# Will this change to a Trainium2 kernel pass its check?

The kernel runs 4 model parts in a row (aimv2, gmlpb, mamba370, rnnt) on the 8 cores of one Trainium2 chip. It is written with Tile and Bass and kept as a source tree under src/, which a build step joins into one file. The check builds it, runs it in the instruction-level simulator with the race detector on, and compares the outputs with a reference. The source before the change passes.

## The change

~~~diff
--- a/src/aimv2/attention.py
+++ b/src/aimv2/attention.py
@@ -69,7 +69,6 @@
         permute(k, range(4))
         k.dve.hold(nc.gpsimd, norm.freed[TILES - 1])
         own = own_rows(k, own_lane)
-        k.pool.hold(nc.gpsimd, k.pool(nc.gpsimd.memset(k["h0"][:], 0.0)))
         rows = vectors.load(k, vector_lane)
         attend.weights(0, 0, lambda j: scores.step(1, 1))
         for b in range(3):
--- a/src/common/consts.py
+++ b/src/common/consts.py
@@ -1,11 +1,10 @@
 from src.common.arena import CONST
-from src.common.dims import ALU, BF16, F32, SEQ, STEPS
+from src.common.dims import ALU, BF16, F32
 PLAN = {
     "ident": (CONST, [128, 128], BF16),
     "ones": (CONST + 256, [128, 128], BF16),
     "causal": (CONST + 512, [128, 128], BF16),
     "identf": (CONST + 768, [128, 128], F32),
-    "sel": (CONST + 1280, [128, STEPS, 32], BF16),
     "eps": (CONST + 2944, [128, 1], F32),
     "fold": (CONST + 2976, [128, 128], F32),
     "fold4": (CONST + 4672, [128, 128], F32),
@@ -43,9 +42,4 @@
     _diagonals(k, "fold4", 0.25, 32)
     _causal(k, "causal")
     _causal(k, "causalf")
-    t, g = k["sel"], k.nc.gpsimd
-    k.pool.hold(g, k.pool(g.memset(t[:], 0.0)))
-    for base in (0, -64):
-        k.pool.hold(g, k.pool(g.affine_select(out=t[:, :, 0:SEQ], in_=t[:, :, 0:SEQ], compare_op=ALU.not_equal, fill=1.0, base=base,
-                                              pattern=[[-SEQ, STEPS], [-1, SEQ]], channel_multiplier=1)))
 
--- a/src/common/vectors.py
+++ b/src/common/vectors.py
@@ -1,18 +1,18 @@
 import concourse.bass as bass
 from src.common.arena import CONST
-from src.common.dims import BF16, F32
+from src.common.dims import BF16, F32, SEQ
 from src.common.pe import flip, flip_out
-FIRST = {"gmlpb_g_a0": 0, "gmlpb_b_a0": 4, "mamba370_g_a": 8, "mamba370_g_o": 16, "taps": 32, "rnnt_g_m": 48, "rnnt_b_m": 52, "rnnt_b_mup": 56}
-ROWS = 72
+FIRST = {"gmlpb_g_a0": 0, "gmlpb_b_a0": 4, "mamba370_g_a": 8, "mamba370_g_o": 16, "taps": 32, "rnnt_g_m": 48, "rnnt_b_m": 52, "rnnt_b_mup": 56, "rnnt_b_in": 72}
+ROWS = 84
 PLAN = {
     "rows": (CONST + 3488, [ROWS, 128], BF16),
-    "cols": (CONST + 3744, [128, ROWS], F32),
+    "cols": (CONST + 1280, [128, ROWS], F32),
     "urows": (CONST + 4032, [16, 96], BF16),
     "ucols": (CONST + 4224, [96, 16], F32),
     "skip": (CONST + 4288, [128, 2], BF16),
     "hdt": (CONST + 4320, [128, 2, 4], BF16),
     "hf": (CONST + 4352, [128, 4], F32),
-    "h0": (CONST + 4384, [128, 128], BF16),
+    "h0": (CONST + 1664, [SEQ, 512], BF16),
     "ghalf": (CONST + 4640, [128, 4], F32),
 }
 def column(k, name, n):
@@ -34,8 +34,7 @@
         lane.dma(start(out=out, in_=ins["mamba370_skip"][h:h + 1].partition_broadcast(64), allow_slow_non_contiguous=True))
     for i, n in enumerate(("dt_bias", "a_log")):
         lane.dma(start(out=k["hdt"][:, i, :], in_=ins[f"mamba370_{n}"].partition_broadcast(128)))
-    for g in range(4):
-        lane.dma(start(out=k["h0"][32 * g:32 * g + 6, :], in_=ins["rnnt_h0"][:, 128 * g:128 * g + 128]))
+    lane.dma(start(out=k["h0"][:], in_=ins["rnnt_h0"]))
     return lane.n
 def turn(k, banks):
     view, c = flip(k, banks[0], k["rows"], ROWS, 1)
--- a/src/mamba370/sequence.py
+++ b/src/mamba370/sequence.py
@@ -65,7 +65,7 @@
         mix.join(3)
         mix.product(3, vd)
         end = mix.finish(1, nc.vector, k.dve)
-        finished(k, ["rrow", "bo", "bmd"], (k.io[0], rows))
+        finished(k, ["bo", "bmd"], (k.io[0], rows))
         finished(k, "send5_0", (k.pool, first))
         finished(k, "send5_1", (k.dve, end))
         first_out(k, 1, k.bank[7])
--- a/src/rnnt/drive.py
+++ b/src/rnnt/drive.py
@@ -1,30 +1,22 @@
-from src.common.dims import A
+from src.common.dims import A, ALU
 from src.common.pe import flip, flip_out, mm
+from src.common.vectors import column
+GATES = (("r", 0, 3), ("n", 2, 5), ("z", 1, 7))
 def drive(k, ready):
-    nc, pe, act, dve = k.nc, k.pe, k.act, k.dve
-    xT, out = k["rxT"], k["drive"]
+    nc, pe, dve, xT = k.nc, k.pe, k.dve, k["rxT"]
     dve.hold(nc.tensor, ready)
-    view, c = flip(k, k.bank[7], k["y2"][0:A, 0:512], A, 4)
+    view, c = flip(k, k.bank[2], k["y2"][0:A, 0:512], A, 4)
     dve.hold(nc.tensor, flip_out(k, xT[:], view, c))
     k.stream.ready(nc.tensor, "rin0", "rin1")
-    for bank, at in ((2, 0), (3, 1)):
-        gates = ((0, 0), (2, 64)) if at == 0 else ((1, 0),)
-        for kt in range(5):
-            for gate, row in gates:
-                ps = k.bank[bank][row:row + A, :]
-                if kt < 4:
-                    last = mm(k, ps, xT[:, kt, :], k[f"rin{kt // 2}"][:, kt % 2, gate, :], kt == 0)
-                else:
-                    last = mm(k, ps, k["ones"][0:1, 0:A], k["rrow"][:, 512 * gate:512 * gate + 512], False, True)
-        c = pe(last)
-        pe.hold(nc.scalar, c)
-        if at == 0:
-            act(nc.scalar.copy(out[0:A, 0, :], k.bank[2][0:A, :]))
-            pe.hold(nc.vector, c)
-            dve(nc.vector.tensor_copy(out[64:64 + A, 0, :], k.bank[2][64:64 + A, :]))
-        else:
-            act(nc.scalar.copy(out[0:A, 1, :], k.bank[3][0:A, :]))
+    bias, done = column(k, "rnnt_b_in", 12), {}
+    for name, gate, bank in GATES:
+        out = k.bank[bank][:, 0:4 * A].rearrange("p (t a) -> p t a", t=4)
+        for t in range(4):
+            for kt in range(4):
+                last = mm(k, out[:, t], k[f"rin{kt // 2}"][:, kt % 2, gate, 128 * t:128 * t + 128], xT[:, kt, :], kt == 0, kt == 3)
+        pe.hold(nc.vector, pe(last))
+        done[name] = dve(nc.vector.tensor_tensor(k[f"drive_{name}"][:], out, bias[:, 4 * gate:4 * gate + 4].unsqueeze(2).to_broadcast([128, 4, A]), ALU.add))
     for h in range(2):
-        k.stream.release(f"rin{h}", pe, c)
-    return [(dve, dve.n), (act, act.n)]
+        k.stream.release(f"rin{h}", pe, pe.n)
+    return done
 
--- a/src/rnnt/last.py
+++ b/src/rnnt/last.py
@@ -1,10 +1,10 @@
 from src.aimv2.down import rest_out
 from src.common.dims import LN_EXP, SIGMOID
-from src.common.pe import Feed, warm
+from src.common.pe import Feed
 from src.common.section import behind, finished, section
 from src.mamba370 import own
+from src.rnnt import loop
 from src.rnnt.drive import drive
-from src.rnnt.loop import loop
 from src.rnnt.mlp import mlp, residual, statistics
 def last(k):
     nc = k.nc
@@ -12,32 +12,32 @@
         nc.scalar.preload_act_table_set(LN_EXP)
         gained, squared = own.gains_out(k)
         k.dve.hold(nc.gpsimd, gained[1])
-        nc.gpsimd.memset(k["trC"][:], 0.0)
-        padded = k.pool(nc.gpsimd.memset(k["hT2"][:], 0.0))
+        padded = k.pool(nc.gpsimd.memset(k["trC"][:], 0.0))
+        state = loop.first(k, k.bank[5])
         first = Feed(own.w_out(k, 0, gained, lambda: k.act.hold(nc.vector, scale), k.bank[2]))
         first.take(8)
         scale = own.sums(k, squared[1], k.bank[1])
         nc.scalar.preload_act_table_set(SIGMOID)
         first.drain()
         ready = k.dve.n
-        ready = drive(k, ready)
+        loop.early(k, state)
+        driven = drive(k, ready)
         k.pool.hold(nc.vector, padded)
         k.stream.issue("rup0")
         k.stream.issue("rdn0")
         half = []
-        rest = Feed(own.w_out(k, 1, gained, lambda: None, k.bank[1]))
-        def between(i, place):
-            if i == 6 and place:
+        rest = Feed(own.w_out(k, 1, gained, lambda: None, k.bank[3]))
+        def between(i):
+            if i == 7:
                 half.append(residual(k, 0, k.dve.n))
-            elif rest.take() < 1:
+            elif not rest.take(2):
                 k.stream.issue("rdn1")
-                warm(k, k.bank[3], 1)
         def after(i):
-            if i == 7:
+            if i == 8:
                 statistics(k, 0, half[0])
-            if i == 0:
+            if i == 1:
                 rest_out(k, k.bank[0])
-        end = loop(k, ready, between, after)
+        end = loop.loop(k, driven, between, after)
         nc.scalar.preload_act_table_set(LN_EXP)
         end = mlp(k, end)
         finished(k, "y3", (k.dve, end))
--- a/src/rnnt/loads.py
+++ b/src/rnnt/loads.py
@@ -17,7 +17,6 @@
 DENSE += [(f"rdn{h}", [128, 8, 512], _plain("rnnt_w_mdown", 0, 512, 1024 * h, 1024 * h + 1024)) for h in range(2)]
 def biases(k, lane):
     start = k.nc.sync.dma_start
-    lane.dma(start(out=k["rrow"][:], in_=k.ins["rnnt_b_in"].unsqueeze(0)))
     for t, name in (("bo", "rnnt_b_o"), ("bmd", "rnnt_b_mdown")):
         for j in range(4):
             lane.dma(start(out=k[t][32 * j:32 * j + 32, :], in_=k.ins[name][128 * j:128 * j + 128].partition_broadcast(32)))
--- a/src/rnnt/loop.py
+++ b/src/rnnt/loop.py
@@ -1,77 +1,71 @@
-from src.common.dims import A, ACT, ALU, SEQ, STEPS
-from src.common.pe import mm
-R, N, Z, TURN = 4, 5, 2, 6
+from src.common.dims import ACT, ALU, SEQ, STEPS
+from src.common.pe import flip, mm
+R, N, Z = 4, 1, 6
 BACK = ((R, 1), (N, 0), (Z, 2))
-DRIVE = {R: (0, 0, 0), N: (64, 0, 128), Z: (0, 1, 0)}
-def turn(k, slot, *terms):
-    nc, pe, dve = k.nc, k.pe, k.dve
-    six = k["ident"][:].rearrange("p (g b) -> p g b", g=4)[:, :, 0:SEQ]
-    out = k.bank[TURN][:, 0:4 * SEQ].rearrange("p (g b) -> p g b", g=4)
-    for i, (term, ready) in enumerate(terms):
-        dve.hold(nc.tensor, ready)
-        last = mm(k, out, term, six, i == 0, i == len(terms) - 1)
-    pe.hold(nc.vector, pe(last))
-    c = dve(nc.vector.tensor_copy(k["hT2"][:, slot % 2, :, 0:SEQ], out))
-    if slot:
-        dve(nc.vector.tensor_copy(k["trC"][:, :, SEQ * (slot - 1):SEQ * slot], out))
-    return c
-def drive_part(k, i, bank, lane, c):
-    row, gate, lo = DRIVE[bank]
-    lane.hold(k.nc.tensor, c)
-    for g in range(4):
-        mm(k, k.bank[bank][32 * g:32 * g + 32, lo:lo + 128], k["sel"][row:row + A, i, :], k["drive"][row:row + A, gate, 128 * g:128 * g + 128], True)
-def loop(k, ready, between, after):
+def _sums(bank):
+    return bank[:, 0:4 * SEQ].rearrange("p (t b) -> p t b", t=4)
+def _slot(t, i):
+    return t[:, :, SEQ * i:SEQ * i + SEQ]
+def _back(k, bank, gate, state, fresh):
+    out = _sums(k.bank[bank])
+    for t in range(4):
+        for kt in range(4):
+            last = mm(k, out[:, t], k[f"rback{kt // 2}"][:, kt % 2, gate, 128 * t:128 * t + 128], state[:, kt, :], fresh and kt == 0, kt == 3)
+    return k.pe(last)
+def _drive(k, bank, name, i, start=True):
+    return mm(k, _sums(k.bank[bank]), k["ident"][:], _slot(k[f"drive_{name}"], i), start)
+def first(k, bank):
+    nc, dve = k.nc, k.dve
+    view, c = flip(k, bank, k["h0"][:], SEQ, 4)
+    k.pe.hold(nc.vector, c)
+    dve(nc.vector.tensor_copy(k["h0T"][:], view))
+    return dve(nc.vector.tensor_copy(k["state0"][:], view))
+def early(k, ready):
+    k.dve.hold(k.nc.tensor, ready)
+    k.stream.ready(k.nc.tensor, "rback0", "rback1")
+    return {bank: _back(k, bank, gate, k["h0T"], True) for bank, gate in BACK if bank != N}
+def loop(k, driven, between, after):
     nc, pe, act, dve = k.nc, k.pe, k.act, k.dve
-    state = [k["state0"], k["state1"]]
-    rg, zg, ng, rn, rn2, zh, omz, nt, zhb, ntb = (k[n] for n in ("rg", "zg", "ng", "rn", "rn2", "zh", "omz", "nt", "zhb", "ntb"))
-    first = dve(nc.vector.tensor_copy(state[0][:], k["h0"][:]))
-    flipped = turn(k, 0, (k["h0"][:], first))
-    for lane, c in ready:
-        lane.hold(nc.tensor, c)
-    k.stream.ready(nc.tensor, "rback0", "rback1")
-    for bank in (R, N, Z):
-        drive_part(k, 0, bank, dve, 0)
+    rg, zg, ng, rn, rn2, gap, part = (k[n] for n in ("rg", "zg", "ng", "rn", "rn2", "gap", "part"))
+    read, moved = {}, 0
     for i in range(STEPS):
-        old, new = state[i % 2], state[1 - i % 2]
-        dve.hold(nc.tensor, flipped)
+        old, new = k[f"state{i % 2}"], k[f"state{1 - i % 2}"]
+        state = _slot(k["trC"], i - 1) if i else k["h0T"]
         done = {}
         for bank, gate in BACK:
-            for kt in range(4):
-                for g in range(4):
-                    w = k[f"rback{kt // 2}"][:, kt % 2, gate, 128 * g:128 * g + 128]
-                    last = mm(k, k.bank[bank][32 * g:32 * g + 32, 0:128], k["hT2"][:, i % 2, kt, :], w, False, kt == 3)
-            done[bank] = pe(last)
+            name = {R: "r", Z: "z"}.get(bank)
+            if name and i:
+                act.hold(nc.tensor, read[bank])
+                _drive(k, bank, name, i)
+            dve.hold(nc.tensor, moved)
+            if name and not i:
+                dve.hold(nc.tensor, driven[name])
+                done[bank] = pe(_drive(k, bank, name, 0, False))
+            else:
+                done[bank] = _back(k, bank, gate, state, not name)
         pe.hold(nc.scalar, done[R])
-        r_read = act(nc.scalar.activation(rg[:], k.bank[R][:, 0:128], ACT.Sigmoid))
+        read[R] = act(nc.scalar.activation(rg[:], _sums(k.bank[R]), ACT.Sigmoid))
+        act.hold(nc.vector, read[R])
+        pe.hold(nc.vector, done[N])
+        dve(nc.vector.tensor_tensor(rn[:], rg[:], _sums(k.bank[N]), ALU.mult))
+        dve.hold(nc.vector)
+        c = dve(nc.vector.tensor_tensor(rn2[:], rn[:], _slot(k["drive_n"], i), ALU.add))
+        dve.hold(nc.scalar, c)
+        c = act(nc.scalar.activation(ng[:], rn2[:], ACT.Tanh))
         pe.hold(nc.scalar, done[Z])
-        z_ready = act(nc.scalar.activation(zg[:], k.bank[Z][:, 0:128], ACT.Sigmoid))
-        z_read = act(nc.scalar.activation(omz[:], k.bank[Z][:, 0:128], ACT.Sigmoid, scale=-1.0))
-        act.hold(nc.vector, r_read)
-        pe.hold(nc.vector, done[N])
-        dve(nc.vector.tensor_tensor(rn[:], rg[:], k.bank[N][:, 0:128], ALU.mult))
+        read[Z] = act(nc.scalar.activation(zg[:], _sums(k.bank[Z]), ACT.Sigmoid))
+        act.hold(nc.vector, c)
+        dve(nc.vector.tensor_tensor(gap[:], old[:], ng[:], ALU.subtract))
+        act.hold(nc.vector, read[Z])
         dve.hold(nc.vector)
-        n_read = dve(nc.vector.tensor_tensor(rn2[:], rn[:], k.bank[N][:, 128:256], ALU.add))
-        dve.hold(nc.scalar, n_read)
-        act(nc.scalar.activation(ng[:], rn2[:], ACT.Tanh))
-        act.hold(nc.vector, z_ready)
-        kept = dve(nc.vector.tensor_tensor(zhb[:], zg[:], old[:], ALU.mult))
-        dve(nc.vector.tensor_tensor(zh[:], zg[:], old[:], ALU.mult))
-        act.hold(nc.vector)
-        added = dve(nc.vector.tensor_tensor(ntb[:], ng[:], omz[:], ALU.mult))
-        dve(nc.vector.tensor_tensor(nt[:], ng[:], omz[:], ALU.mult))
+        dve(nc.vector.tensor_tensor(part[:], zg[:], gap[:], ALU.mult))
+        dve.hold(nc.vector)
+        moved = dve(nc.vector.tensor_tensor(_slot(k["trC"], i), ng[:], part[:], ALU.add))
         if i + 1 < STEPS:
-            drive_part(k, i + 1, R, act, r_read)
-        between(i, 0)
-        if i + 1 < STEPS:
-            drive_part(k, i + 1, N, dve, n_read)
-            drive_part(k, i + 1, Z, act, z_read)
-        between(i, 1)
-        flipped = turn(k, i + 1, (zhb[:], kept), (ntb[:], added))
-        if i + 1 < STEPS:
-            dve.hold(nc.vector, added + 1)
-            dve(nc.vector.tensor_tensor(new[:], nt[:], zh[:], ALU.add))
+            dve(nc.vector.tensor_tensor(new[:], ng[:], part[:], ALU.add))
+        between(i)
         after(i)
     for h in range(2):
         k.stream.release(f"rback{h}", pe, pe.n)
-    return dve.n
+    return moved
 
--- a/src/rnnt/plan.py
+++ b/src/rnnt/plan.py
@@ -1,17 +1,13 @@
 from src.common.arena import EXTRA
 from src.common.arena import WORK as W
-from src.common.dims import A, BF16, F32
-from src.rnnt.config import DIM, GATES
+from src.common.dims import A, BF16, F32, SEQ
 PLAN = {
-    "rrow": (EXTRA + 1024, [1, GATES], BF16),
     "rxT": (W + 41760, [128, 4, A], BF16),
-    "drive": (W + 42272, [128, 2, DIM], BF16),
-    "hT2": (W + 45344, [128, 2, 4, 32], BF16),
-    "zhb": (W + 45856, [128, 128], BF16),
-    "ntb": (W + 46112, [128, 128], BF16),
-    "state0": (W + 48160, [128, 128], F32),
-    "state1": (W + 48672, [128, 128], F32),
-    **{n: (W + 49440 + 512 * i, [128, 128], F32) for i, n in enumerate(("rg", "zg", "ng", "rn", "rn2", "zh", "omz", "nt"))},
+    "drive_r": (W + 42272, [128, 4, A], BF16),
+    "drive_z": (W + 42752, [128, 4, A], BF16),
+    "drive_n": (W + 43232, [128, 4, A], F32),
+    "h0T": (W + 44192, [128, 4, SEQ], BF16),
+    **{n: (W + 44256 + 96 * i, [128, 4, SEQ], F32) for i, n in enumerate(("state0", "state1", "rg", "zg", "ng", "rn", "rn2", "gap", "part"))},
     "trC": (W + 53536, [128, 4, 64], BF16),
     "bo": (EXTRA + 4096, [128, 128], BF16),
     "bmd": (EXTRA + 4352, [128, 128], BF16),
~~~

## Review

The diff rebuilds drive and loop on mm, flip and flip_out from src/common/pe.py, keeps Feed in last.py, and calls mm with new start and stop arguments on slices of one bank. What do mm and flip in src/common/pe.py pass to the tensor engine for start, stop and ordering, and what does Feed.take return?

~~~text
$ cat -n src/common/pe.py | sed -n '1,70p'
1	from src.common.dims import ALU, BF16
2	def mm(k, out, lhsT, rhs, start, stop=False):
3	    return k.nc.tensor.matmul(out, lhsT, rhs, start=start, stop=stop, skip_group_check=True)
4	def flip(k, bank, src, n, tiles, width=128):
5	    step = 1024 // tiles
6	    ps = bank[:].bitcast(BF16).rearrange("p (t n) -> p t n", n=step)
7	    for t in range(tiles):
8	        last = k.nc.tensor.transpose(ps[0:width, t, 0:n], src[:, width * t:width * t + width], k["ident"][0:n, 0:n])
9	    return ps[0:width, :, 0:n], k.pe(last)
10	def flip_out(k, out, view, count, cols=None):
11	    k.pe.hold(k.nc.vector, count)
12	    if cols is None:
13	        return k.dve(k.nc.vector.tensor_copy(out, view))
14	    tiles = view.shape[1]
15	    for t in range(tiles):
16	        c = k.dve(k.nc.vector.tensor_scalar(out[:, t, :], view[:, t, :], cols[:, t:t + 1], cols[:, tiles + t:tiles + t + 1], ALU.mult, ALU.add))
17	    return c
18	class Feed:
19	    def __init__(self, *pieces):
20	        self.queue = list(pieces)
21	    def add(self, *pieces):
22	        self.queue += pieces
23	    def take(self, n=1):
24	        for i in range(n):
25	            while self.queue:
26	                try:
27	                    next(self.queue[0])
28	                    break
29	                except StopIteration:
30	                    self.queue.pop(0)
31	            else:
32	                return i
33	        return n
34	    def drain(self):
35	        while self.take():
36	            pass
37	def warm(k, bank, n, columns=512):
38	    for _ in range(n):
39	        last = k.nc.tensor.matmul(bank[:, 0:columns], k["ones"][:], k["ones"][:, 0:1].to_broadcast([128, columns]), start=True, stop=True)
40	    return k.pe(last)
~~~

In src/common/pe.py, mm hands start and stop through unchanged with skip_group_check=True, and Feed.take returns how many steps it took through its queued pieces. In the diff, early starts four column groups in one bank and step 0 then adds drive with start False. Which lines in docs state what start does to the rest of a PSUM bank?

~~~text
$ grep -rnE 'start=|pending|zero.?region|accumulat' docs
(library or docs, not printed)
~~~

The lines docs/trainium-docs/engines/06-advanced-details.md:154-155 and memories/02-psum.md:13 say that start clears written marks, not data, over the bank for the quadrants it writes, and that an unmarked column is overwritten. The four starts of early could so unmark groups 0 to 2 before drive. Which lines in lib/concourse show whether the simulator does the same?

~~~text
$ grep -rnE 'has_written|zero_region|zero region|skip_group_check' lib/concourse
(library or docs, not printed)
~~~

The docs grep pointed to docs/trainium-docs/memories/02-psum.md:13 for the extent that a start clears, which decides whether the adds of step 0 in the new loop meet marked or unmarked columns. What do lines 5 to 64 of that page say about a second start in the same bank followed by an add?

~~~text
$ cat -n docs/trainium-docs/memories/02-psum.md | sed -n '5,64p'
(library or docs, not printed)
~~~

Docs lines 13-14 of memories/02-psum.md answer that one start unmarks its whole bank per quadrant; the lib/concourse hits name no simulator rule, left open. New tiles reach W+45120 (44256 + 9 x 96) where the old drive ended at W+44320 (42272 + 2048). Which src lines place neighbours there, or use h0, sel, rrow or the removed names?

~~~text
$ grep -rnE 'W \+ (3[5-9]|4[0-9])[0-9]{3}|\bh0\b|"sel"|rrow|"hT2"|rnnt_b_in|"trC"|^(CONST|WORK|EXTRA)|\bA = |STEPS =|SEQ =|STEPS, |"cols"' src
src/aimv2/project.py:25:    x0, x1, h0, h1 = k["x1_0"], k["x1_1"], k["h2_0"], k["h2_1"]
src/aimv2/project.py:29:        act(nc.scalar.activation(h0[:, cols], x0[:, cols], ACT.Square, scale=1 / 32, accum_out=st[0:ABC, n:n + 1]))
src/aimv2/project.py:36:    scaled = [dve(nc.vector.scalar_tensor_tensor(h0[:, 512 * n:512 * n + 512], x0[:, 512 * n:512 * n + 512], st[0:ABC, 3:4], k["gm_0"][:, 512 * n:512 * n + 512],
src/aimv2/project.py:46:        view, c = flip(k, k.bank[6 + n], h0[:, 512 * n:512 * n + 512], ABC, 4)
src/aimv2/plan.py:16:    **{f"xn{i}": (W + 36864 + 2048 * i, [128, DIM], BF16) for i in range(XN)},
src/aimv2/plan.py:17:    **{f"xt{i}": (W + 45056 + 2048 * i, [128, DIM], BF16) for i in range(TILES)},
src/aimv2/plan.py:18:    **{f"pT{i}": (W + 38912 + 1024 * i, [128, 512], BF16) for i in range(PT)},
src/aimv2/plan.py:19:    "diag": (W + 47104, [128, 4, 128], BF16),
src/aimv2/plan.py:20:    "nmb0": (W + 48128, [128, 512], BF16),
src/aimv2/plan.py:21:    "nmb1": (W + 49152, [128, 512], BF16),
src/aimv2/plan.py:39:    "sg0": (W + 39808, [128, 3, OWN], BF16),
src/aimv2/plan.py:40:    "sg1": (W + 40768, [128, 3, OWN], BF16),
src/aimv2/attention.py:72:        k.pool.hold(nc.gpsimd, k.pool(nc.gpsimd.memset(k["h0"][:], 0.0)))
src/aimv2/attend.py:62:                    out, cells = out.rearrange("p c (i j) -> p c i j", i=STEPS), cells.rearrange("p (i c j) -> p c i j", i=STEPS, c=CORES)
src/common/arena.py:5:CONST = 0
src/common/arena.py:7:WORK = 22 * KB
src/common/arena.py:11:EXTRA = RING + SLOT * SLOTS
src/common/dims.py:6:STEPS, SEQ = 10, 6
src/common/dims.py:10:    return t[0:480, 0:width].rearrange("(i c j) f -> c i j f", i=STEPS, c=CORES, j=SEQ)
src/common/consts.py:8:    "sel": (CONST + 1280, [128, STEPS, 32], BF16),
src/common/consts.py:46:    t, g = k["sel"], k.nc.gpsimd
src/common/vectors.py:9:    "cols": (CONST + 3744, [128, ROWS], F32),
src/common/vectors.py:15:    "h0": (CONST + 4384, [128, 128], BF16),
src/common/vectors.py:19:    return k["cols"][:, FIRST[name]:FIRST[name] + n]
src/common/vectors.py:38:        lane.dma(start(out=k["h0"][32 * g:32 * g + 6, :], in_=ins["rnnt_h0"][:, 128 * g:128 * g + 128]))
src/common/vectors.py:42:    flip_out(k, k["cols"][:].unsqueeze(1), view, c)
src/gmlpb/plan.py:10:    "gs": (W + 41728, [ABC, HALF], BF16),
src/gmlpb/plan.py:11:    "bs": (W + 44800, [ABC, HALF], BF16),
src/gmlpb/plan.py:12:    "brow": (W + 47872, [128, HALF], BF16),
src/mamba370/mix.py:55:        view = lambda t: t.rearrange("p (i c j) -> p c i j", i=STEPS, c=CORES)
src/mamba370/project.py:10:        ready.append((lane, lane(copy(hT[:, t, 0:480].rearrange("p (i c j) -> p i c j", i=STEPS, c=CORES), recv[:, :, t, 0:A].rearrange("p c (i j) -> p i c j", i=STEPS)))))
src/mamba370/sequence.py:68:        finished(k, ["rrow", "bo", "bmd"], (k.io[0], rows))
src/mamba370/plan.py:6:    "dtap": (W + 41728, [128, 16, 128], BF16),
src/mamba370/plan.py:18:    "run3": (W + 47872, [12, T], BF16),
src/mamba370/plan.py:19:    "th0": (W + 49920, [128, T], BF16),
src/rnnt/drive.py:18:                    last = mm(k, ps, k["ones"][0:1, 0:A], k["rrow"][:, 512 * gate:512 * gate + 512], False, True)
src/rnnt/last.py:15:        nc.gpsimd.memset(k["trC"][:], 0.0)
src/rnnt/last.py:16:        padded = k.pool(nc.gpsimd.memset(k["hT2"][:], 0.0))
src/rnnt/loop.py:14:    c = dve(nc.vector.tensor_copy(k["hT2"][:, slot % 2, :, 0:SEQ], out))
src/rnnt/loop.py:16:        dve(nc.vector.tensor_copy(k["trC"][:, :, SEQ * (slot - 1):SEQ * slot], out))
(56 lines in all)
~~~

The grep showed mamba370/plan.py:6 placing dtap at W+41728 for 16 x 128 x 2 bytes, to W+45824, under h0T and state0; hits end at 56 with 16 unprinted here. In the diff, first fills h0T and state0 before w_out. What enters the section in src/rnnt/last.py, and what does it wait for?

~~~text
$ cat -n src/rnnt/last.py | sed -n '1,50p'
1	from src.aimv2.down import rest_out
2	from src.common.dims import LN_EXP, SIGMOID
3	from src.common.pe import Feed, warm
4	from src.common.section import behind, finished, section
5	from src.mamba370 import own
6	from src.rnnt.drive import drive
7	from src.rnnt.loop import loop
8	from src.rnnt.mlp import mlp, residual, statistics
9	def last(k):
10	    nc = k.nc
11	    with section(k, "last"):
12	        nc.scalar.preload_act_table_set(LN_EXP)
13	        gained, squared = own.gains_out(k)
14	        k.dve.hold(nc.gpsimd, gained[1])
15	        nc.gpsimd.memset(k["trC"][:], 0.0)
16	        padded = k.pool(nc.gpsimd.memset(k["hT2"][:], 0.0))
17	        first = Feed(own.w_out(k, 0, gained, lambda: k.act.hold(nc.vector, scale), k.bank[2]))
18	        first.take(8)
19	        scale = own.sums(k, squared[1], k.bank[1])
20	        nc.scalar.preload_act_table_set(SIGMOID)
21	        first.drain()
22	        ready = k.dve.n
23	        ready = drive(k, ready)
24	        k.pool.hold(nc.vector, padded)
25	        k.stream.issue("rup0")
26	        k.stream.issue("rdn0")
27	        half = []
28	        rest = Feed(own.w_out(k, 1, gained, lambda: None, k.bank[1]))
29	        def between(i, place):
30	            if i == 6 and place:
31	                half.append(residual(k, 0, k.dve.n))
32	            elif rest.take() < 1:
33	                k.stream.issue("rdn1")
34	                warm(k, k.bank[3], 1)
35	        def after(i):
36	            if i == 7:
37	                statistics(k, 0, half[0])
38	            if i == 0:
39	                rest_out(k, k.bank[0])
40	        end = loop(k, ready, between, after)
41	        nc.scalar.preload_act_table_set(LN_EXP)
42	        end = mlp(k, end)
43	        finished(k, "y3", (k.dve, end))
44	        behind(k)
~~~

The imports of src/rnnt/last.py in the diff name src.common.section, which holds section, finished and behind. How do these order a new section's tiles at the same bytes after the readers and writers of the section before, such as dtap in mamba370/plan.py:6?

~~~text
$ cat -n src/common/section.py | sed -n '1,60p'
1	from contextlib import contextmanager
2	@contextmanager
3	def section(k, name):
4	    for lane in k.lanes:
5	        lane.restart()
6	    k.stream.restart()
7	    k.used, k.early, done = {}, {}, {}
8	    with k.tc.tile_critical(name=name, done=done):
9	        yield
10	        ends = [(lane, lane.n) for lane in k.lanes if lane.n and lane not in k.loose]
11	        for tensor_name, tensor in k.used.items():
12	            for lane, count in k.early.get(tensor_name, ends):
13	                done.setdefault((lane.sem, count), []).append(tensor[:])
14	        for lane in k.lanes:
15	            if lane.n:
16	                done.setdefault((lane.sem, lane.n), [])
17	    k.used = None
18	def finished(k, names, *at):
19	    for n in [names] if isinstance(names, str) else names:
20	        k.early[n] = at
21	def behind(k):
22	    t = k["scrap"]
23	    k.dve(k.nc.vector.memset(t[0:1, 0:1], 0.0))
24	    k.act(k.nc.scalar.copy(t[32:33, 0:1], k["eps"][32:33, :]))
25	    if k.pool.n:
26	        k.pool.hold(k.nc.gpsimd)
27	        k.pool(k.nc.gpsimd.memset(t[64:65, 0:1], 0.0))
~~~

Vectors placement in the diff moves cols and h0 over the former sel and adds 12 rows from row 72, while the diff's hunk in load leaves the row fill unseen. Do the lines of src/common/vectors.py load every FIRST name, rnnt_b_in included, and which bank does turn use?

~~~text
$ cat -n src/common/vectors.py | sed -n '1,60p'
1	import concourse.bass as bass
2	from src.common.arena import CONST
3	from src.common.dims import BF16, F32
4	from src.common.pe import flip, flip_out
5	FIRST = {"gmlpb_g_a0": 0, "gmlpb_b_a0": 4, "mamba370_g_a": 8, "mamba370_g_o": 16, "taps": 32, "rnnt_g_m": 48, "rnnt_b_m": 52, "rnnt_b_mup": 56}
6	ROWS = 72
7	PLAN = {
8	    "rows": (CONST + 3488, [ROWS, 128], BF16),
9	    "cols": (CONST + 3744, [128, ROWS], F32),
10	    "urows": (CONST + 4032, [16, 96], BF16),
11	    "ucols": (CONST + 4224, [96, 16], F32),
12	    "skip": (CONST + 4288, [128, 2], BF16),
13	    "hdt": (CONST + 4320, [128, 2, 4], BF16),
14	    "hf": (CONST + 4352, [128, 4], F32),
15	    "h0": (CONST + 4384, [128, 128], BF16),
16	    "ghalf": (CONST + 4640, [128, 4], F32),
17	}
18	def column(k, name, n):
19	    return k["cols"][:, FIRST[name]:FIRST[name] + n]
20	def load(k, lane):
21	    nc, ins, rows = k.nc, k.ins, k["rows"]
22	    start, pid = nc.gpsimd.dma_start, nc.gpsimd.partition_id()
23	    for name, lo in FIRST.items():
24	        if name != "taps":
25	            src = ins[name].rearrange("(k p) -> k p", p=128)
26	            lane.dma(start(out=rows[lo:lo + src.shape[0], :], in_=src))
27	    taps, lo = ins["mamba370_taps"], FIRST["taps"]
28	    for f in range(2):
29	        lane.dma(start(out=rows[lo + 4 * f:lo + 4 * f + 4, :], in_=taps[:, bass.ds(pid * 256 + 128 * f, 128)]))
30	        lane.dma(start(out=rows[lo + 8 + 4 * f:lo + 12 + 4 * f, :], in_=taps[:, 2048 + 128 * f:2176 + 128 * f]))
31	    lane.dma(start(out=k["urows"][:], in_=ins["gmlpb_b_in0"][0:1536].rearrange("(u p) -> u p", p=96)))
32	    for h in range(4):
33	        out = k["skip"][64 * (h % 2):64 * (h % 2) + 64, h // 2:h // 2 + 1]
34	        lane.dma(start(out=out, in_=ins["mamba370_skip"][h:h + 1].partition_broadcast(64), allow_slow_non_contiguous=True))
35	    for i, n in enumerate(("dt_bias", "a_log")):
36	        lane.dma(start(out=k["hdt"][:, i, :], in_=ins[f"mamba370_{n}"].partition_broadcast(128)))
37	    for g in range(4):
38	        lane.dma(start(out=k["h0"][32 * g:32 * g + 6, :], in_=ins["rnnt_h0"][:, 128 * g:128 * g + 128]))
39	    return lane.n
40	def turn(k, banks):
41	    view, c = flip(k, banks[0], k["rows"], ROWS, 1)
42	    flip_out(k, k["cols"][:].unsqueeze(1), view, c)
43	    view, c = flip(k, banks[1], k["urows"], 16, 1, 96)
44	    flip_out(k, k["ucols"][:].unsqueeze(1), view, c)
~~~

The vectors lines answer that lines 23-26 load each FIRST name but taps, which lines 27-30 load, so rnnt_b_in fills rows 72 to 83; turn takes banks[0] from its caller. section.py:8-13 hands used tiles with counts to tile_critical, whose waits remain unread. Last.py:13 and 17 start gains and w_out before drive. Which banks, readers and tiles do own's gains_out, sums and w_out use?

~~~text
$ cat -n src/mamba370/own.py | sed -n '1,70p'
1	from src.common.dims import AB, ACT, ALU
2	from src.common.pe import flip, flip_out
3	from src.common.norms import rstd
4	from src.common.section import finished
5	from src.common.vectors import column
6	from src.mamba370.config import INNER
7	def norm_in(k, ready, bank):
8	    nc, dve, act, y, st = k.nc, k.dve, k.act, k["y1"], k["mstats"]
9	    dve.hold(nc.vector, ready)
10	    c = dve(nc.vector.scalar_tensor_tensor(k["mjunk"][:], y[0:AB, :], 1 / 512, y[0:AB, :], ALU.mult, ALU.mult, accum_out=st[0:AB, 0:1]))
11	    act.hold(nc.vector, rstd(k, st[0:AB, 1:2], st[0:AB, 0:1], [(dve, c)]))
12	    c = dve(nc.vector.tensor_scalar(k["hn"][:], y[0:AB, :], st[0:AB, 1:2], None, ALU.mult))
13	    dve.hold(nc.tensor, c)
14	    view, c = flip(k, bank, k["hn"][:], AB, 4)
15	    return flip_out(k, k["send4"][:], view, c)
16	def gains_out(k):
17	    nc, g = k.nc, column(k, "mamba370_g_o", 16).rearrange("p (c f) -> p f c", f=2)
18	    gained, squared = [], []
19	    for f in range(2):
20	        m = k[f"recv5_{f}"]
21	        gained.append(k.dve(nc.vector.tensor_tensor(k["mg"][:, f], m[:], g[:, f].unsqueeze(2).to_broadcast([128, 8, AB]), ALU.mult)))
22	        squared.append(k.act(nc.scalar.activation(k["sq"][:, f], m[:], ACT.Square)))
23	    return gained, squared
24	def sums(k, squared, bank):
25	    nc, pe, st = k.nc, k.pe, k["mstats"]
26	    k.act.hold(nc.tensor, squared)
27	    for q in range(16):
28	        last = nc.tensor.matmul(bank[0:AB, 0:1], k["sq"][:, q // 8, q % 8, :], k["ones"][:, 0:1], start=q == 0, stop=q == 15)
29	    c = pe(last)
30	    finished(k, "sq", (k.act, squared), (pe, c))
31	    pe.hold(nc.vector, c)
32	    c = k.dve(nc.vector.tensor_scalar(st[0:AB, 4:5], bank[0:AB, 0:1], 1 / INNER, None, ALU.mult))
33	    return rstd(k, st[0:AB, 5:6], st[0:AB, 4:5], [(k.dve, c)])
34	def w_out(k, n, gained, scale, bank):
35	    nc, pe = k.nc, k.pe
36	    for q in range(16):
37	        if q % 8 == 0:
38	            k.dve.hold(nc.tensor, gained[q // 8])
39	            k.stream.ready(nc.tensor, f"mwo{n}0", f"mwo{n}1")
40	        tile = 2 * (q % 8) + q // 8
41	        last = nc.tensor.matmul(bank[0:AB, :], k["mg"][:, q // 8, q % 8, :], k[f"mwo{n}{tile // 8}"][:, tile % 8, :], start=q == 0, stop=q == 15)
42	        if q == 15:
43	            c = pe(last)
44	            for h in range(2):
45	                k.stream.release(f"mwo{n}{h}", pe, c)
46	            pe.hold(nc.vector, c)
47	            scale()
48	            c = k.dve(nc.vector.scalar_tensor_tensor(k["y2"][:, 512 * n:512 * n + 512], bank[0:AB, :], k["mstats"][0:AB, 5:6], k["y1"][0:AB, :], ALU.mult, ALU.add))
49	            finished(k, "y2", (k.dve, c))
50	        yield
~~~

own.py answers that last uses recv5, mg, sq, mstats, y1, y2; sums reads bank 1 on DVE at 32 and w_out reads its bank on DVE at 48, so held DVE counts cover both. With mamba370/plan.py:6 printed earlier, do mg, sq or recv5 lie over the new tiles at W+44192 to W+45120?

~~~text
$ cat -n src/mamba370/plan.py | sed -n '1,55p'
1	from src.common.arena import EXTRA, RECV
2	from src.common.arena import WORK as W
3	from src.common.dims import AB, BF16, CORES, F32
4	from src.mamba370.config import DIM, T
5	PLAN = {
6	    "dtap": (W + 41728, [128, 16, 128], BF16),
7	    "hn": (W + 16896, [AB, 512], BF16),
8	    "mjunk": (W + 17920, [AB, 512], BF16),
9	    "send4": (W + 18944, [128, 4, AB], BF16),
10	    "mstats": (W + 64896, [128, 8], F32),
11	    "recv4": (RECV + 8704, [128, CORES, 4, AB], BF16),
12	    "mhT": (W + 20448, [128, 4, T], BF16),
13	    "pre": (W + 24544, [128, 4, 516], BF16),
14	    "u": (W + 28672, [128, 4, T], BF16),
15	    "zs": (W + 9728, [128, 2, T], BF16),
16	    **{n: (EXTRA + 64 * i, [128, 4, 4], F32) for i, n in enumerate(("xb", "ab", "da", "runp"))},
17	    "parts": (EXTRA + 256, [128, 4, 12], BF16),
18	    "run3": (W + 47872, [12, T], BF16),
19	    "th0": (W + 49920, [128, T], BF16),
20	    "th1": (W + 50944, [128, T], BF16),
21	    "runc": (W + 51968, [128, 4, 4], F32),
22	    "dtc": (W + 52032, [128, 4, 4], F32),
23	    "vd": (W + 52096, [128, 4, 4, 64], BF16),
24	    "gtd": (W + 54144, [128, 4, 128], BF16),
25	    "gto": (W + 55168, [128, 768], BF16),
26	    "fdd0": (W + 56704, [128, 4, 128], BF16),
27	    "fdo0": (W + 57728, [128, 768], BF16),
28	    "fdo1": (W + 16896, [128, 768], BF16),
29	    "fdd1": (W + 18432, [128, 4, 128], BF16),
30	    "dg": (W + 59264, [128, 4, 128], F32),
31	    **{f"ltd{i}": (W + 61312 + 1024 * i, [128, 4, 128], BF16) for i in range(2)},
32	    **{f"lto{i}": (W + (63360 if i == 0 else 8192), [128, 768], BF16) for i in range(2)},
33	    "mix": (W + 6144, [128, T], F32),
34	    "send5_0": (EXTRA + 6144, [128, CORES, AB], BF16),
35	    "send5_1": (EXTRA + 7168, [128, CORES, AB], BF16),
36	    "recv5_0": (RECV + 12800, [128, CORES, AB], BF16),
37	    "recv5_1": (RECV + 13824, [128, CORES, AB], BF16),
38	    "mg": (W + 24576, [128, 2, CORES, AB], BF16),
39	    "sq": (W + 26624, [128, 2, CORES, AB], BF16),
40	    "y2": (W + 22528, [AB, DIM], BF16),
41	}
~~~

mamba370/plan.py:10 and 38-40 answer that mg, sq, y2 and mstats lie clear of W+44192; recv5 counts from RECV, unread. The step 0 loss needs a nonzero start state, so the value of rnnt_h0 still weighs. Which lines of src declare or fill inputs such as rnnt_h0, or place other tiles of rnnt/plan.py in the W range?

~~~text
$ grep -rnE 'rnnt_h0|def inputs|random|normal\(|zeros\(|rnnt/plan.py|RECV =|W \+ 4[0-9]{4}\b.*(rg|hm|rx|hT2|st|bo)|src/rnnt' src
src/main.py:21:        "rnnt_h0": (EIGHT, None),
src/common/arena.py:6:RECV = 6 * KB
src/common/vectors.py:38:        lane.dma(start(out=k["h0"][32 * g:32 * g + 6, :], in_=ins["rnnt_h0"][:, 128 * g:128 * g + 128]))
src/rnnt/plan.py:14:    **{n: (W + 49440 + 512 * i, [128, 128], F32) for i, n in enumerate(("rg", "zg", "ng", "rn", "rn2", "zh", "omz", "nt"))},
~~~

The grep shows rnnt_h0 declared at src/main.py:21 with no values and RECV at 6 KB in arena.py:6; the other rnnt tiles stay open. reference.py decides whether the overwritten step 0 sum matters: do its opening lines fill rnnt_h0 or scale it?

~~~text
$ cat -n reference.py | sed -n '1,80p'
1	"""4 layers in a row; each one after the first takes a block of the output before it, and every output is returned.
2	1. One AIMv2-large layer on 1280 positions.
3	2. gMLP-B on 768 positions.
4	3. Mamba-2-370M (quadratic form) on 512 positions.
5	4. One RNN-T prediction LSTM over 10 steps of 48 sequences (rows are step by step).
6	"""
7	import jax
8	import jax.numpy as jnp
9	
10	kernel_name = "stack_aimv2_gmlpb_mamba370_rnnt"
11	
12	
13	def _draw(key, shape, scale, shift):
14	    return (shift + scale * jax.random.normal(key, shape, jnp.float32)).astype(jnp.bfloat16)
15	
16	
17	def setup_inputs():
18	    ks = jax.random.split(jax.random.key(0), 49)
19	    return {
20	        "aimv2_x": _draw(ks[0], (1280, 1024), 1.0, 0.0),
21	        "aimv2_g_a": _draw(ks[1], (1024,), 0.1, 1.0),
22	        "aimv2_w_q": _draw(ks[2], (1024, 1024), 0.040625, 0.0),
23	        "aimv2_w_k": _draw(ks[3], (1024, 1024), 0.040625, 0.0),
24	        "aimv2_w_v": _draw(ks[4], (1024, 1024), 0.03125, 0.0),
25	        "aimv2_w_o": _draw(ks[5], (1024, 1024), 0.0625, 0.0),
26	        "aimv2_g_m": _draw(ks[6], (1024,), 0.1, 1.0),
27	        "aimv2_w_gate": _draw(ks[7], (1024, 2816), 0.03125, 0.0),
28	        "aimv2_w_up": _draw(ks[8], (1024, 2816), 0.03125, 0.0),
29	        "aimv2_w_down": _draw(ks[9], (2816, 1024), 0.018844, 0.0),
30	        "gmlpb_g_a0": _draw(ks[12], (512,), 0.1, 1.0),
31	        "gmlpb_b_a0": _draw(ks[13], (512,), 0.1, 0.0),
32	        "gmlpb_w_in0": _draw(ks[14], (512, 3072), 0.044194, 0.0),
33	        "gmlpb_b_in0": _draw(ks[15], (3072,), 0.1, 0.0),
34	        "gmlpb_g_s0": _draw(ks[16], (1536,), 0.1, 1.0),
35	        "gmlpb_b_s0": _draw(ks[17], (1536,), 0.1, 0.0),
36	        "gmlpb_w_pos0": _draw(ks[18], (768, 768), 0.036084, 0.0),
37	        "gmlpb_b_pos0": _draw(ks[19], (768, 1), 0.1, 1.0),
38	        "gmlpb_w_out0": _draw(ks[20], (1536, 512), 0.025516, 0.0),
39	        "gmlpb_b_out0": _draw(ks[21], (512,), 0.1, 0.0),
40	        "mamba370_g_a": _draw(ks[24], (1024,), 0.1, 1.0),
41	        "mamba370_w_z": _draw(ks[25], (1024, 2048), 0.03125, 0.0),
42	        "mamba370_w_u": _draw(ks[26], (1024, 2304), 0.03125, 0.0),
43	        "mamba370_taps": _draw(ks[27], (4, 2304), 0.5, 0.0),
44	        "mamba370_dt_bias": _draw(ks[28], (32,), 0.3, -2.0),
45	        "mamba370_a_log": _draw(ks[29], (32,), 0.5, 0.0),
46	        "mamba370_skip": _draw(ks[30], (32,), 0.1, 1.0),
47	        "mamba370_w_dt": _draw(ks[31], (1024, 32), 0.015625, 0.0),
48	        "mamba370_g_o": _draw(ks[32], (2048,), 0.1, 1.0),
49	        "mamba370_w_o": _draw(ks[33], (2048, 1024), 0.022097, 0.0),
50	        "rnnt_w_in": _draw(ks[36], (512, 1536), 0.044194, 0.0),
51	        "rnnt_b_in": _draw(ks[37], (1536,), 0.1, 0.0),
52	        "rnnt_w_back": _draw(ks[38], (512, 1536), 0.044194, 0.0),
53	        "rnnt_h0": _draw(ks[39], (48, 512), 0.5, 0.0),
54	        "rnnt_w_o": _draw(ks[40], (512, 512), 0.088388, 0.0),
55	        "rnnt_b_o": _draw(ks[41], (512,), 0.1, 0.0),
56	        "rnnt_g_m": _draw(ks[42], (512,), 0.1, 1.0),
57	        "rnnt_b_m": _draw(ks[43], (512,), 0.1, 0.0),
58	        "rnnt_w_mup": _draw(ks[44], (512, 2048), 0.044194, 0.0),
59	        "rnnt_b_mup": _draw(ks[45], (2048,), 0.1, 0.0),
60	        "rnnt_w_mdown": _draw(ks[46], (2048, 512), 0.022097, 0.0),
61	        "rnnt_b_mdown": _draw(ks[47], (512,), 0.1, 0.0),
62	    }
63	
64	
65	def _rms(v, gain, eps):
66	    return v * jax.lax.rsqrt(jnp.mean(v * v, axis=-1, keepdims=True) + eps) * gain
67	
68	
69	def _ln(v, gain, bias, eps):
70	    c = v - jnp.mean(v, axis=-1, keepdims=True)
71	    return c * jax.lax.rsqrt(jnp.mean(c * c, axis=-1, keepdims=True) + eps) * gain + bias
72	
73	
74	def _aimv2(x, g_a, w_q, w_k, w_v, w_o, g_m, w_gate, w_up, w_down):
75	    x, g_a, w_q, w_k, w_v, w_o, g_m, w_gate, w_up, w_down = (a.astype(jnp.float32) for a in (x, g_a, w_q, w_k, w_v, w_o, g_m, w_gate, w_up, w_down))
76	    h = _rms(x, g_a, 1e-05)
77	    q = (h @ w_q).reshape(1280, 8, 1, 128)
78	    k = (h @ w_k).reshape(1280, 8, 128)
79	    val = (h @ w_v).reshape(1280, 8, 128)
80	    s = jnp.einsum("tkge,rke->kgtr", q, k) * 0.088388348
~~~

reference.py:52-53 answers that rnnt_h0 is drawn with scale 0.5 and rnnt_w_back with 0.044194, so the step 0 recurrent sums are not zero. The rnnt tiles outside the diff's hunk and the waits of tile_critical were not read and stay open. Does the run on the changed kernel end in wrong outputs?

## Verdict

1. early runs _back for R and Z with fresh True: groups t = 0 to 3 share one bank over 128 partitions, each starting at kt == 0. Step 0 then adds the drive through _drive with start False over the same 24 columns.
2. Before, drive_part started each 32-partition quadrant once and the recurrent products added with start False. From step 1 the new code starts once through _drive, then adds; N takes no later add.
3. docs 02-psum.md:13-14: start clears the marks, not the data, of the whole bank in its quadrants; an unmarked column is overwritten. The start of t = 3 unmarks t = 0 to 2, so the drive overwrites their recurrent sums; t = 3 alone accumulates.
4. The simulator likely agrees: the old N product added with start False to columns 0:128, and its only start wrote 128:256, yet that source passes.
5. reference.py:53 draws rnnt_h0 at scale 0.5, so r and z of step 0 are wrong for groups t = 0 to 2 and feed later steps.
6. Closed: bank 1 and bank 3 reuse, by own.py:32 and 48 with the DVE holds; bias rows by vectors.py:23. The CONST tiles listed in the diff fit: h0 ends at 1664 + 1024 = 2688, below eps at 2944.
7. Open: dtap (mamba370/plan.py:6) under the new tiles, whose ordering lies in unread tile_critical, and unread rnnt tiles; both weigh less.

Forecast: wrong values.

## The check

~~~text
tile_stack_aimv2_gmlpb_mamba370_rnnt.py: 49 modules, 1942 lines
Relative error of output 0 in the simulator: 3.386e-03
Relative error of output 1 in the simulator: 5.366e-03
Relative error of output 2 in the simulator: 7.172e-03
Relative error of output 3 in the simulator: 2.828e-02
E   AssertionError: relative error 2.827639e-02 > 2e-2 in output 3
E   assert 0.028276388773107928 < 0.02
1 failed
~~~

## Finding the cause

The check answers yes: outputs 0 to 2 are below 2e-2 and output 3 is at 2.83e-02, so the RNN-T layer alone fails, as wrong values. In src/rnnt/loop.py, which lines hold the starts of early and the add of step 0?

~~~text
$ cat -n src/rnnt/loop.py | sed -n '1,72p'
1	from src.common.dims import ACT, ALU, SEQ, STEPS
2	from src.common.pe import flip, mm
3	R, N, Z = 4, 1, 6
4	BACK = ((R, 1), (N, 0), (Z, 2))
5	def _sums(bank):
6	    return bank[:, 0:4 * SEQ].rearrange("p (t b) -> p t b", t=4)
7	def _slot(t, i):
8	    return t[:, :, SEQ * i:SEQ * i + SEQ]
9	def _back(k, bank, gate, state, fresh):
10	    out = _sums(k.bank[bank])
11	    for t in range(4):
12	        for kt in range(4):
13	            last = mm(k, out[:, t], k[f"rback{kt // 2}"][:, kt % 2, gate, 128 * t:128 * t + 128], state[:, kt, :], fresh and kt == 0, kt == 3)
14	    return k.pe(last)
15	def _drive(k, bank, name, i, start=True):
16	    return mm(k, _sums(k.bank[bank]), k["ident"][:], _slot(k[f"drive_{name}"], i), start)
17	def first(k, bank):
18	    nc, dve = k.nc, k.dve
19	    view, c = flip(k, bank, k["h0"][:], SEQ, 4)
20	    k.pe.hold(nc.vector, c)
21	    dve(nc.vector.tensor_copy(k["h0T"][:], view))
22	    return dve(nc.vector.tensor_copy(k["state0"][:], view))
23	def early(k, ready):
24	    k.dve.hold(k.nc.tensor, ready)
25	    k.stream.ready(k.nc.tensor, "rback0", "rback1")
26	    return {bank: _back(k, bank, gate, k["h0T"], True) for bank, gate in BACK if bank != N}
27	def loop(k, driven, between, after):
28	    nc, pe, act, dve = k.nc, k.pe, k.act, k.dve
29	    rg, zg, ng, rn, rn2, gap, part = (k[n] for n in ("rg", "zg", "ng", "rn", "rn2", "gap", "part"))
30	    read, moved = {}, 0
31	    for i in range(STEPS):
32	        old, new = k[f"state{i % 2}"], k[f"state{1 - i % 2}"]
33	        state = _slot(k["trC"], i - 1) if i else k["h0T"]
34	        done = {}
35	        for bank, gate in BACK:
36	            name = {R: "r", Z: "z"}.get(bank)
37	            if name and i:
38	                act.hold(nc.tensor, read[bank])
39	                _drive(k, bank, name, i)
40	            dve.hold(nc.tensor, moved)
41	            if name and not i:
42	                dve.hold(nc.tensor, driven[name])
43	                done[bank] = pe(_drive(k, bank, name, 0, False))
44	            else:
45	                done[bank] = _back(k, bank, gate, state, not name)
46	        pe.hold(nc.scalar, done[R])
47	        read[R] = act(nc.scalar.activation(rg[:], _sums(k.bank[R]), ACT.Sigmoid))
48	        act.hold(nc.vector, read[R])
49	        pe.hold(nc.vector, done[N])
50	        dve(nc.vector.tensor_tensor(rn[:], rg[:], _sums(k.bank[N]), ALU.mult))
51	        dve.hold(nc.vector)
52	        c = dve(nc.vector.tensor_tensor(rn2[:], rn[:], _slot(k["drive_n"], i), ALU.add))
53	        dve.hold(nc.scalar, c)
54	        c = act(nc.scalar.activation(ng[:], rn2[:], ACT.Tanh))
55	        pe.hold(nc.scalar, done[Z])
56	        read[Z] = act(nc.scalar.activation(zg[:], _sums(k.bank[Z]), ACT.Sigmoid))
57	        act.hold(nc.vector, c)
58	        dve(nc.vector.tensor_tensor(gap[:], old[:], ng[:], ALU.subtract))
59	        act.hold(nc.vector, read[Z])
60	        dve.hold(nc.vector)
61	        dve(nc.vector.tensor_tensor(part[:], zg[:], gap[:], ALU.mult))
62	        dve.hold(nc.vector)
63	        moved = dve(nc.vector.tensor_tensor(_slot(k["trC"], i), ng[:], part[:], ALU.add))
64	        if i + 1 < STEPS:
65	            dve(nc.vector.tensor_tensor(new[:], ng[:], part[:], ALU.add))
66	        between(i)
67	        after(i)
68	    for h in range(2):
69	        k.stream.release(f"rback{h}", pe, pe.n)
70	    return moved
~~~

src/rnnt/loop.py:13 holds the starts, one for each t, and line 43 the step 0 add. Those lines do not show every user of banks 4 and 6; the diff's drive uses 2, 3, 5 and 7. Does one start at t = 0, kt = 0 for the bank bring output 3 under 2e-2?

Output 3 alone is over the limit, at 2.83e-02 against 2e-2. The change moved the recurrent products of step 0 for R and Z into early, ahead of the drive. In src/rnnt/loop.py:13, _back with fresh True issues a start at kt == 0 of each t, four in one bank. A start clears the written marks of its whole bank in the quadrants written, so after t = 3 the sums of t = 0, 1 and 2 keep their data without marks. Line 43 then calls _drive with start False over all 24 columns: it overwrites those three groups and adds to t = 3 alone. The gates r and z of step 0 thus lose rnnt_h0 times rnnt_w_back for groups t = 0, 1 and 2, and the error passes on through the state.

~~~diff
--- a/src/rnnt/loop.py
+++ b/src/rnnt/loop.py
@@ -10,7 +10,7 @@
     out = _sums(k.bank[bank])
     for t in range(4):
         for kt in range(4):
-            last = mm(k, out[:, t], k[f"rback{kt // 2}"][:, kt % 2, gate, 128 * t:128 * t + 128], state[:, kt, :], fresh and kt == 0, kt == 3)
+            last = mm(k, out[:, t], k[f"rback{kt // 2}"][:, kt % 2, gate, 128 * t:128 * t + 128], state[:, kt, :], fresh and t == kt == 0, kt == 3)
     return k.pe(last)
 def _drive(k, bank, name, i, start=True):
     return mm(k, _sums(k.bank[bank]), k["ident"][:], _slot(k[f"drive_{name}"], i), start)
~~~

The check likely passes. The single start unmarks the whole bank, the first product of each later t overwrites its unmarked columns, and all 24 columns are marked when the drive of step 0 adds to them. The N bank follows the same rule. Output 3 likely falls under 2e-2, near the errors of the other outputs.

~~~text
tile_stack_aimv2_gmlpb_mamba370_rnnt.py: 49 modules, 1942 lines
Relative error of output 0 in the simulator: 3.386e-03
Relative error of output 1 in the simulator: 5.366e-03
Relative error of output 2 in the simulator: 7.172e-03
Relative error of output 3 in the simulator: 8.438e-03
1 passed
~~~

## Why

In the changed src/rnnt/loop.py, early has _back form the step 0 recurrent sums of R and Z with a start at kt == 0 for each t, four per bank. docs/trainium-docs/memories/02-psum.md says that start=True clears the written marks, not the data, of the bank holding the output, in the quadrants written; a start=False matmul overwrites unmarked columns and accumulates on marked ones. By that rule, _drive overwrote groups t = 0 to 2. Output 3 failed at 2.83e-02; with `t == kt == 0` it passed at 8.438e-03. The edit also changes N's starts; the runs do not separate the banks.

In these runs, output 3 failed when other groups' starts in the same bank and quadrants fell between the first product and the last add of R and Z sums, and held where none did.

Read before the verdict: src/common/pe.py:1-70, docs/trainium-docs/memories/02-psum.md:5-64, src/rnnt/last.py:1-50, src/common/section.py:1-60, src/common/vectors.py:1-60, src/mamba370/own.py:1-70, src/mamba370/plan.py:1-55, reference.py:1-80.
